# Will this change to a Trainium2 kernel pass its check?

The kernel runs 3 model parts in a row (bertb, ebf, cerebras) on the 8 cores of one Trainium2 chip. It is written with Tile and Bass and kept as a source tree under src/, which a build step joins into one file. The check builds it, runs it in the instruction-level simulator with the race detector on, and compares the outputs with a reference. The source before the change passes.

## The change

~~~diff
--- a/src/bertb/plan.py
+++ b/src/bertb/plan.py
@@ -41,7 +41,7 @@
         ("tmp1", [120, D], F32, 29952),
     ]
     return A.table(arena, A.WORK, A.END, first + over_xs + ffn)
-PE_PROJECT, PE_ATTEND, PE_VEC, PE_OUT, PE_NORM, PE_UP, PE_DOWN, PE_END = 0, 16, 19, 22, 24, 28, 52, 57
+PE_PROJECT, PE_ATTEND, PE_VEC, PE_OUT, PE_NORM, PE_UP, PE_DOWN, PE_END = 1, 17, 20, 23, 25, 29, 53, 58
 ATT = {"sc": 48, "mx": 48, "nm": 16, "rw": 16, "rc": 5, "st": 50, "ex": 50, "av": 50, "mv": 5}
 B_KQV, B_O, B_DOWN = 0, 576, 1344
 def units(ins):
--- a/src/common/consts.py
+++ b/src/common/consts.py
@@ -12,14 +12,14 @@
             ("vec_rows", [128, 3, 128], BF16, 3072),
             ("par", [128, 8], F32, 3840),
             ("pid", [128, 1], U32, 3872),
-            ("pid_f", [128, 1], F32, 3904),
+            ("id_row", [128, 2], BF16, 3904),
             ("bit", [128, 1], U32, 3936),
             ("stat", [128, 32], F32, 3968),
         ],
     )
 def load_id(nc, s, t):
-    nc.sync.dma_start(out=t["pid"][:], in_=bass.AP(nc.partition_id_tensor, 0, [[0, 128], [1, 1]])).then_inc(s.first["pid"], 16)
-def emit(nc, s, n, t):
+    nc.sync.dma_start(out=t["pid"][0:1], in_=bass.AP(nc.partition_id_tensor, 0, [[1, 1], [1, 1]])).then_inc(s.first["pid"], 16)
+def emit(nc, s, n, arena, t):
     nc.vector.memset(t["rows0"][:], 0.0).then_inc(s.dve, 1)
     nc.vector.memset(t["vec_rows"][:], 0.0).then_inc(s.dve, 1)
     nc.vector.memset(t["ones"][:], 1.0).then_inc(s.dve, 1)
@@ -31,15 +31,19 @@
         nc.gpsimd.affine_select(
             out=t[name][:], in_=t[name][:], compare_op=ALU.not_equal, fill=1.0, base=base, pattern=[[step, width]], channel_multiplier=1
         ).then_inc(s.pool, 1)
-    par, pid_f = t["par"], t["pid_f"]
+    par, row, bit = t["par"], t["id_row"], t["bit"]
     nc.vector.wait_ge(s.first["pid"], 16)
-    nc.vector.tensor_copy(pid_f[:], t["pid"][:]).then_inc(s.dve, 1)
-    nc.vector.tensor_scalar(t["bit"][:], t["pid"][:], 1, None, ALU.bitwise_and).then_inc(s.dve, 1)
+    nc.vector.tensor_copy(row[0:1, 0:1], t["pid"][0:1]).then_inc(s.dve, 1)
+    nc.vector.tensor_scalar(bit[0:1], t["pid"][0:1], 1, None, ALU.bitwise_and).then_inc(s.dve, 1)
     nc.vector.wait_ge(s.dve, n.dve + 6)
-    nc.vector.tensor_scalar(par[:, 2:3], pid_f[:], 0.5, None, ALU.is_gt).then_inc(s.dve, 1)
-    nc.vector.tensor_scalar(par[:, 3:4], pid_f[:], 6.5, None, ALU.is_lt).then_inc(s.dve, 1)
-    nc.vector.tensor_copy(par[:, 0:1], t["bit"][:]).then_inc(s.dve, 1)
-    nc.vector.wait_ge(s.dve, n.dve + 9)
-    nc.vector.tensor_scalar(par[:, 1:2], par[:, 0:1], -1.0, 1.0, ALU.mult, ALU.add).then_inc(s.dve, 1)
-    return n._replace(pool=n.pool + 4, dve=n.dve + 10)
+    nc.vector.tensor_copy(row[0:1, 1:2], bit[0:1]).then_inc(s.dve, 1)
+    nc.tensor.wait_ge(s.dve, n.dve + 7)
+    index = arena.bank(7, 128, 2)
+    nc.tensor.matmul(index, t["ones"][0:1, 0:128], row[0:1, :], start=True, stop=True).then_inc(s.pe, 1)
+    nc.vector.wait_ge(s.pe, n.pe + 1)
+    nc.vector.tensor_copy(par[:, 0:1], index[:, 1:2]).then_inc(s.dve, 1)
+    nc.vector.tensor_scalar(par[:, 1:2], index[:, 1:2], -1.0, 1.0, ALU.mult, ALU.add).then_inc(s.dve, 1)
+    nc.vector.tensor_scalar(par[:, 2:3], index[:, 0:1], 0.5, None, ALU.is_gt).then_inc(s.dve, 1)
+    nc.vector.tensor_scalar(par[:, 3:4], index[:, 0:1], 6.5, None, ALU.is_lt).then_inc(s.dve, 1)
+    return n._replace(pe=n.pe + 1, pool=n.pool + 4, dve=n.dve + 11)
 
--- a/src/schedule.py
+++ b/src/schedule.py
@@ -45,7 +45,7 @@
     load.first_act(k)
 def bertb(k, pid):
     nc, s, t = k.nc, k.s, k.t
-    n = consts.emit(nc, s, Counts(), t)
+    n = consts.emit(nc, s, Counts(), k.arena, t)
     load.first_pool(k)
     early = [u for u in k.u.values() if not u.after]
     stream.load(nc, s, early[:6])
~~~

## Review

The diff moves the core index from a 128-partition broadcast load to a one-partition load, and spreads it by a matmul into bank 7 in consts.emit. The first hunk of src/common/consts.py is the starting point. Which tiles, counts and waits surround the changed lines, and which instructions make up the dve counts?

~~~text
$ cat -n src/common/consts.py | sed -n '1,60p'
1	from concourse import bass
2	from src.common import arena as A
3	from src.common.types import ALU, BF16, F32, U32
4	def tensors(arena):
5	    return A.table(
6	        arena, A.CONST, A.DIAG,
7	        [
8	            ("ident", [128, 128], BF16, 0),
9	            ("flip", [128, 128], BF16, 256),
10	            ("ones", [128, 512], BF16, 512),
11	            ("vec", [128, 384], F32, 1536),
12	            ("vec_rows", [128, 3, 128], BF16, 3072),
13	            ("par", [128, 8], F32, 3840),
14	            ("pid", [128, 1], U32, 3872),
15	            ("pid_f", [128, 1], F32, 3904),
16	            ("bit", [128, 1], U32, 3936),
17	            ("stat", [128, 32], F32, 3968),
18	        ],
19	    )
20	def load_id(nc, s, t):
21	    nc.sync.dma_start(out=t["pid"][:], in_=bass.AP(nc.partition_id_tensor, 0, [[0, 128], [1, 1]])).then_inc(s.first["pid"], 16)
22	def emit(nc, s, n, t):
23	    nc.vector.memset(t["rows0"][:], 0.0).then_inc(s.dve, 1)
24	    nc.vector.memset(t["vec_rows"][:], 0.0).then_inc(s.dve, 1)
25	    nc.vector.memset(t["ones"][:], 1.0).then_inc(s.dve, 1)
26	    nc.vector.memset(t["par"][:, 4:5], -0.5).then_inc(s.dve, 1)
27	    nc.gpsimd.memset(t["ident"][:], 0.0).then_inc(s.pool, 1)
28	    nc.gpsimd.memset(t["flip"][:], 0.0).then_inc(s.pool, 1)
29	    nc.gpsimd.wait_ge(s.pool, n.pool + 2)
30	    for name, base, step, width in (("ident", 0, -1, 128), ("flip", -119, 1, 128)):
31	        nc.gpsimd.affine_select(
32	            out=t[name][:], in_=t[name][:], compare_op=ALU.not_equal, fill=1.0, base=base, pattern=[[step, width]], channel_multiplier=1
33	        ).then_inc(s.pool, 1)
34	    par, pid_f = t["par"], t["pid_f"]
35	    nc.vector.wait_ge(s.first["pid"], 16)
36	    nc.vector.tensor_copy(pid_f[:], t["pid"][:]).then_inc(s.dve, 1)
37	    nc.vector.tensor_scalar(t["bit"][:], t["pid"][:], 1, None, ALU.bitwise_and).then_inc(s.dve, 1)
38	    nc.vector.wait_ge(s.dve, n.dve + 6)
39	    nc.vector.tensor_scalar(par[:, 2:3], pid_f[:], 0.5, None, ALU.is_gt).then_inc(s.dve, 1)
40	    nc.vector.tensor_scalar(par[:, 3:4], pid_f[:], 6.5, None, ALU.is_lt).then_inc(s.dve, 1)
41	    nc.vector.tensor_copy(par[:, 0:1], t["bit"][:]).then_inc(s.dve, 1)
42	    nc.vector.wait_ge(s.dve, n.dve + 9)
43	    nc.vector.tensor_scalar(par[:, 1:2], par[:, 0:1], -1.0, 1.0, ALU.mult, ALU.add).then_inc(s.dve, 1)
44	    return n._replace(pool=n.pool + 4, dve=n.dve + 10)
~~~

The lines gave the count: four memsets (23-26) and lines 36-37 make six, so the new parity copy is the seventh and four par writes make eleven. The schedule.py hunk calls emit in bertb. What does bertb put before and after emit on each engine, and where do n.pe and the PE_ constants go?

~~~text
$ cat -n src/schedule.py | sed -n '1,80p'
1	from contextlib import ExitStack
2	from src.bertb import attend, ffn, load, norms, output, project
3	from src.bertb import plan as bertb_plan
4	from src.cerebras import attend as cer_attend
5	from src.cerebras import fold
6	from src.cerebras import load as cer_load
7	from src.cerebras import mlp as cer_mlp
8	from src.cerebras import out as cer_out
9	from src.cerebras import output as cer_output
10	from src.cerebras import plan as cer_plan
11	from src.cerebras import project as cer_project
12	from src.common import arena as A
13	from src.common import consts, exchange, sems, stream, vec
14	from src.common.kernel import Kernel
15	from src.common.types import BF16, Counts
16	from src.ebf import attend as ebf_attend
17	from src.ebf import gate, hand, merge, mlp, norm_in, taps
18	from src.ebf import load as ebf_load
19	from src.ebf import output as ebf_output
20	from src.ebf import plan as ebf_plan
21	from src.ebf import project as ebf_project
22	def run(tc, ins, outs):
23	    nc = tc.nc
24	    with ExitStack() as stack:
25	        arena = A.Arena(nc, stack)
26	        t = consts.tensors(arena) | bertb_plan.tensors(arena) | ebf_plan.tensors(arena) | cer_plan.tensors(arena)
27	        shapes = {"y0": [1280, 768], "y1": [768, 768], "y1_all": [256, 768], "xpad": [264, 768], "pbpad": [12, ebf_plan.PB]}
28	        dram = {name: nc.dram_tensor(f"{name}_rows", shape, BF16) for name, shape in shapes.items()}
29	        k = Kernel(nc, sems.alloc(tc), t, {}, arena, ins, dram)
30	        done = {(k.s.done, 1): [dram["y0"][:]], (k.s.done, 2): [dram["y1"][:]], (k.s.done, 3): [t["y2_all0"][:]]}
31	        rest = done[k.s.done, 4] = [x[:] for name, x in t.items() if name != "y2_all0"] + [arena.psum[:]]
32	        rest += [dram[x][:] for x in ("y1_all", "xpad", "pbpad")]
33	        with tc.tile_critical(name="stack", done=done):
34	            first_loads(k)
35	            pid = nc.sync.partition_id()
36	            k.u.update(stream.place(arena, bertb_plan.units(ins) + ebf_plan.units(ins, dram["pbpad"], pid) + cer_plan.units(ins, pid)))
37	            rest += [u.tensor[:] for u in k.u.values()]
38	            n = bertb(k, pid)
39	            n = ebf(k, n, pid)
40	            cerebras(k, n, pid)
41	        store(tc, outs, dram, t, pid)
42	def first_loads(k):
43	    consts.load_id(k.nc, k.s, k.t)
44	    load.first_sync(k)
45	    load.first_act(k)
46	def bertb(k, pid):
47	    nc, s, t = k.nc, k.s, k.t
48	    n = consts.emit(nc, s, Counts(), t)
49	    load.first_pool(k)
50	    early = [u for u in k.u.values() if not u.after]
51	    stream.load(nc, s, early[:6])
52	    load.rows_sync(k)
53	    load.own_sync(k, pid)
54	    stream.load(nc, s, early[6:])
55	    vec.load(nc, s, k.ins, t["vec_rows"])
56	    cer_load.columns(k, pid)
57	    ebf_load.position_bias(k)
58	    n = project.frames(k, n)
59	    n = project.emit(k, n)
60	    n = project.half_of_b(k, n)
61	    n = attend.emit(k, n)
62	    n = ffn.pads(k, n)
63	    n = attend.send_segs(k, n)
64	    n = attend.send_rest(k, n)
65	    padded = n.pool
66	    n = ffn.zero_rows(k, n)
67	    load.late_sync(k)
68	    ebf_load.rows(k, n.pool)
69	    ffn.residual(k)
70	    n = vec.transpose(nc, s, n, k.arena, t["vec_rows"], t["ident"], t["vec"], 4)
71	    n = ffn.project(k, n, padded)
72	    exchange.grant(k, "kv_free", pe=n.pe)
73	    stream.load(nc, s, [u for u in k.u.values() if 0 < u.after <= ebf_plan.PE_ATTEND])
74	    n = norms.norm_a(k, n)
75	    n = taps.gate(k, n)
76	    n = taps.merge(k, n)
77	    before_up = n
78	    ffn.up(k, n)
79	    n = ffn.down(k, before_up)
80	    n = norms.norm_m1(k, n, bertb_plan.PE_DOWN + 1)
~~~

Schedule line 48 starts emit from Counts(), and in lines 70-80 vec.transpose takes and returns n, exchange.grant gets n.pe and a stream filter compares after with ebf_plan.PE_ATTEND, so pe counts are both threaded and planned. Hazard one: a fixed PE number that was not moved by one. Which lines of src/ define or use PE_ names or a literal pe count?

~~~text
$ grep -rnE 'PE_[A-Z]+|\.after|pe=[0-9]|s\.pe, [0-9]' src
src/ebf/hand.py:22:    op.then_inc(s.pe, 1)
src/ebf/mlp.py:38:        accumulate(nc, ps, [(weights(c), t["h2T"][:, c, :]) for c in range(6)], after=free).then_inc(s.pe, 1)
src/ebf/mlp.py:56:    op.then_inc(s.pe, 1)
src/ebf/project.py:17:        accumulate(nc, ps, [(w.tensor[:, c, 128 * m : 128 * m + 128], t["haT"][:, c, :]) for c in range(6)], after=free).then_inc(s.pe, 1)
src/ebf/project.py:38:        accumulate(nc, ps, [(t["ha_own"][:, c, :], w.tensor[:, c, part]) for c in range(6)], start=False).then_inc(s.pe, 1)
src/ebf/project.py:66:        accumulate(nc, ps, [(w.tensor[:, c, 128 * m : 128 * m + 128], t["haT"][:, c, :]) for c in range(6)], after=free).then_inc(s.pe, 1)
src/ebf/merge.py:15:            op.then_inc(s.pe, 1)
src/ebf/merge.py:28:        accumulate(nc, ps, [(weights(c), near(t["mixT1"][:, c, :])) for c in range(6)], after=free).then_inc(s.pe, 1)
src/ebf/merge.py:54:        op.then_inc(s.pe, 1)
src/ebf/merge.py:72:    op.then_inc(s.pe, 1)
src/ebf/gate.py:25:        accumulate(nc, ps, [(weights(c), t["hgT"][:, c, :]) for c in range(6)], after=free).then_inc(s.pe, 1)
src/ebf/gate.py:34:    accumulate(k.nc, k.arena.bank(4, 128, LOC), [(ones, k.t["uT"][:, c, :]) for c in range(12)]).then_inc(k.s.pe, 1)
src/ebf/gate.py:49:    accumulate(nc, var, [(t["sq"][:, c, :], t["ones"][:, 0:1]) for c in range(12)]).then_inc(s.pe, 1)
src/ebf/gate.py:60:    accumulate(nc, rstd, [(t["ones_f"][0:LOC, :], t["diag_g"][:])]).then_inc(s.pe, 1)
src/ebf/plan.py:7:PE_NORM = before.PE_END
src/ebf/plan.py:8:PE_KEYS = PE_NORM + 2
src/ebf/plan.py:9:PE_VALUES = PE_KEYS + 6
src/ebf/plan.py:10:PE_GATE = PE_VALUES + 2
src/ebf/plan.py:11:PE_QUERIES = PE_GATE + 26
src/ebf/plan.py:12:PE_SCALE = PE_QUERIES + 6
src/ebf/plan.py:13:PE_ATTEND = PE_SCALE + 1
src/ebf/plan.py:14:PE_PROJECT = PE_ATTEND + 7
src/ebf/plan.py:15:PE_MERGE = PE_PROJECT + 8
src/ebf/plan.py:16:PE_NORM_M = PE_MERGE + 4
src/ebf/plan.py:17:PE_UP = PE_NORM_M + 3
src/ebf/plan.py:18:PE_DOWN = PE_UP + 12
src/ebf/plan.py:19:PE_HAND = PE_DOWN + 1
src/ebf/plan.py:20:PE_END = PE_HAND + 2
src/ebf/plan.py:69:        Unit("ebf_k", [128, 6, D], by_chunks(w("k", 0, D), 3), PE_VALUES),
src/ebf/plan.py:70:        Unit("ebf_v", [128, 6, D], by_chunks(w("v", 0, D), 3), PE_GATE),
src/ebf/plan.py:73:        out.append(Unit(f"ebf_in{b}", [128, 6, D], by_chunks(w("in", D * b, D * b + D), 3), PE_GATE + done))
src/ebf/plan.py:74:    out.append(Unit("ebf_q", [128, 6, D], by_chunks(w("q", 0, D), 3), PE_SCALE))
src/ebf/plan.py:78:        out.append(Unit(f"ebf_bias{b}", [LOC, 6, D], parts[0:2], PE_ATTEND + 2 + 4 * b, parts[2]))
src/ebf/plan.py:80:        out.append(Unit(f"ebf_out{b}", [128, 6, D], by_chunks(rows("out", D * b, D * b + D), 3), PE_PROJECT))
src/ebf/plan.py:81:    out.append(Unit("ebf_o", [128, 6, D], by_chunks(w("o", 0, D), 3), PE_MERGE))
src/ebf/plan.py:83:        out.append(Unit(f"ebf_merge{b}", [128, 6, D], by_chunks(rows("merge", D * b, D * b + D), 3), PE_NORM_M))
src/ebf/plan.py:85:        out.append(Unit(f"ebf_up{b}", [128, 6, D], by_chunks(w("mup", D * b, D * b + D), 3), PE_UP + 6 * b + 6))
src/ebf/plan.py:87:        out.append(Unit(f"ebf_down{b}", [128, 6, D], by_chunks(rows("mdown", D * b, D * b + D), 3), PE_HAND))
src/ebf/conv.py:12:    op.then_inc(s.pe, 1)
src/ebf/conv.py:27:    op.then_inc(s.pe, 1)
(94 lines in all)
~~~

Lines 7-20 of src/ebf/plan.py build each of that plan's numbers from PE_END of the preceding plan, so those shift with it; the list stopped at 40 of 94 lines, leaving src/bertb unshown. Which lines of src/bertb use the PE_ names, waits on s.pe, or arena banks, and does any hold a literal?

~~~text
$ grep -rnE 'PE_[A-Z]+|s\.pe, [a-z0-9]*[^1)]|bank\(|first_mm|wait_ge\(s\.pe' src/bertb
src/bertb/project.py:3:from src.bertb.plan import B_KQV, PE_ATTEND
src/bertb/project.py:45:            nc.scalar.wait_ge(s.pe, pe)
src/bertb/project.py:48:            nc.vector.wait_ge(s.pe, pe)
src/bertb/project.py:63:        ps = k.arena.bank(4 + g % 4, 128, size)
src/bertb/project.py:67:        nc.vector.wait_ge(s.pe, n.pe + done + g + 1)
src/bertb/project.py:68:        nc.scalar.wait_ge(s.pe, n.pe + done + g + 1)
src/bertb/project.py:88:        ps = k.arena.bank(4 + c % 2, 128, 128, 128 * i)
src/bertb/project.py:92:    nc.scalar.wait_ge(s.pe, n.pe + c + 1)
src/bertb/project.py:93:    v = k.arena.bank(4 + c % 2, 128, size).rearrange("p (i h c) -> p i h c", i=tiles, h=2)
src/bertb/project.py:100:    nc.gpsimd.wait_ge(s.pe, PE_ATTEND)
src/bertb/plan.py:44:PE_PROJECT, PE_ATTEND, PE_VEC, PE_OUT, PE_NORM, PE_UP, PE_DOWN, PE_END = 0, 16, 19, 22, 24, 28, 52, 57
src/bertb/plan.py:54:        out.append(Unit(f"bertb_wo{h}", [128, 4, D], [(lo, a), (hi, b)], PE_NORM))
src/bertb/plan.py:57:        out.append(Unit(f"bertb_up{b}", [128, 6, 768], by_chunks(src, 3), PE_UP + 6 * b + 6))
src/bertb/plan.py:60:        out.append(Unit(f"bertb_down{b}", [128, 6, D], by_chunks(src, 3), PE_DOWN + b + 2))
src/bertb/ffn.py:2:from src.bertb.plan import ATT, B_DOWN, B_O, PE_VEC
src/bertb/ffn.py:12:    return [k.arena.bank(bank, 64, 384, row0=64 * b) for b in range(2)]
src/bertb/ffn.py:14:    k.nc.gpsimd.wait_ge(k.s.pe, PE_VEC)
src/bertb/ffn.py:54:        ps, free = k.arena.bank(h % 4, 128, LOC), (s.act, n.act + h - 3) if h >= 4 else None
src/bertb/ffn.py:57:        nc.scalar.wait_ge(s.pe, n.pe + h + 1)
src/bertb/attend.py:17:def mix_bank(c):
src/bertb/attend.py:24:    ps = k.arena.bank(j % 3, m, n)
src/bertb/attend.py:42:    row = k.arena.bank(mix_bank(c), 1, m, 128 * u, row0=64)
src/bertb/attend.py:47:    k.nc.scalar.copy(k.t[f"q{head}"][64:65, q0 : q0 + nq], k.arena.bank(mix_bank(c), 1, nq, row0=64)).then_inc(k.s.att["rc"], 1)
src/bertb/attend.py:55:    accumulate(nc, k.arena.bank(3 + e % 3, 128, nq), [(keys, queries)], after=(att["ex"], e - 2) if e >= 3 else None).then_inc(att["st"], 1)
src/bertb/attend.py:62:    nc.scalar.activation(out=k.t["pt"][:, e % RING, 0:nq], in_=k.arena.bank(3 + e % 3, 128, nq), func=ACT.Exp).then_inc(att["ex"], 1)
src/bertb/attend.py:69:        nc, k.arena.bank(mix_bank(c), 128, nq), [(values, exps)], start=i == 0, stop=i == N_KEY - 1, after=(att["ex"], e + 1)
src/bertb/attend.py:77:    nc.scalar.activation(out=t["rinv"][:, 0:nq], in_=k.arena.bank(mix_bank(c), 64, nq, row0=64), func=ACT.Ln).then_inc(s.act, 1)
src/bertb/attend.py:85:    num, rinv = k.arena.bank(mix_bank(c), 64, nq), t["rinv"][:, 0:nq]
src/bertb/attend.py:125:    nc.scalar.wait_ge(s.pe, n.pe)
src/bertb/attend.py:126:    nc.vector.wait_ge(s.pe, n.pe)
src/bertb/load.py:3:from src.bertb.plan import B_DOWN, B_O, PE_OUT
src/bertb/load.py:27:    nc.sync.wait_ge(s.pe, PE_OUT)
src/bertb/norms.py:23:    x1, x0 = pair(k.arena, 2, 120), k.arena.bank(0, 128, 384)
src/bertb/norms.py:24:    nc.vector.wait_ge(s.pe, n.pe - 1)
src/bertb/norms.py:27:    nc.vector.wait_ge(s.pe, n.pe)
src/bertb/norms.py:36:    nc.vector.wait_ge(s.pe, n.pe + 1)
src/bertb/norms.py:38:    nc.scalar.wait_ge(s.pe, n.pe + 2)
src/bertb/norms.py:47:        nc.vector.wait_ge(s.pe, n.pe + 3 + b)
src/bertb/norms.py:58:    nc.vector.wait_ge(s.pe, pe)
src/bertb/norms.py:68:    ps = k.arena.bank(4, 128, 384)
(41 lines in all)
~~~

The grep showed PE_ uses at project.py 100, ffn.py 14 and load.py 27, all by name; project.py line 63 takes bank 4 + g % 4, hence bank 7 at g = 3. Hazard two: that matmul may overwrite bank 7 before the new par reads. What orders it, and where do the s.pe and s.dve waits in project.py take their numbers?

~~~text
$ cat -n src/bertb/project.py | sed -n '1,80p'
1	from concourse import bass
2	from src.bertb.config import HALF, HEAD, SEG0, T
3	from src.bertb.plan import B_KQV, PE_ATTEND
4	from src.common.mm import accumulate
5	from src.common.types import ACT, ALU
6	CHUNKS = ((0, 512), (512, 512), (1024, 256))
7	SELECT = 8
8	def frames(k, n):
9	    nc, s, t = k.nc, k.s, k.t
10	    nc.gpsimd.wait_ge(s.pool, n.pool)
11	    for name in ("qa", "ka", "kb", "qb"):
12	        nc.gpsimd.memset(t[name][64:128, :], 0.0).then_inc(s.pool, 1)
13	    nc.gpsimd.wait_ge(s.pool, n.pool + 4)
14	    for head in range(2):
15	        nc.gpsimd.memset(t["vab"][:, :, head, HEAD:], 1.0).then_inc(s.pool, 1)
16	    nc.gpsimd.wait_ge(s.pool, n.pool + 6)
17	    for name in ("ka", "kb"):
18	        nc.gpsimd.memset(t[name][64:65, :], 1.0).then_inc(s.pool, 1)
19	    return n._replace(pool=n.pool + 8)
20	def select(k, n):
21	    nc, s, par = k.nc, k.s, k.t["par"]
22	    rows = k.t["rows0"][0:1, B_KQV : B_KQV + 576].rearrange("p (i c) -> p i c", i=3)
23	    nc.vector.wait_ge(s.first["row"], 48)
24	    nc.vector.wait_ge(s.dve, n.dve)
25	    for i, (w, p) in enumerate([(rows, 1)] + [(k.t["wkqv"][:, i], 128) for i in range(3)]):
26	        if i:
27	            nc.vector.wait_ge(s.first["w" + "kqv"[i - 1]], 16)
28	        nc.vector.tensor_scalar(w[:, :, 0:64], w[:, :, 0:64], par[0:p, 1:2], None, ALU.mult).then_inc(s.dve, 1)
29	        nc.vector.wait_ge(s.dve, n.dve + 2 * i + 1)
30	        nc.vector.scalar_tensor_tensor(w[:, :, 0:64], w[:, :, 128:192], par[0:p, 0:1], w[:, :, 0:64], ALU.mult, ALU.add).then_inc(s.dve, 1)
31	def transposes(k, n, lo, hi):
32	    nc, s, t = k.nc, k.s, k.t
33	    for i in range(lo, hi):
34	        bank = i % 4
35	        nc.tensor.wait_ge(s.first[f"x{i // 2}"], 16)
36	        if i >= 4:
37	            nc.tensor.wait_ge(s.act if i % 2 else s.dve, (n.act if i % 2 else n.dve) + evacs(i - 4))
38	        for c in range(6):
39	            op = nc.tensor.transpose(k.arena.bank16(bank, 128, 128, 128 * c), t["xs"][:, i, 128 * c : 128 * c + 128], t["ident"][:])
40	        op.then_inc(s.pe, 1)
41	        src = k.arena.bank16(bank, 128, 768).rearrange("p (c q) -> p c q", c=6)
42	        dst = t["xT"][:, :, 128 * i : 128 * i + 128]
43	        pe = n.pe + i + 2 * (i // 4) + 1
44	        if i % 2:
45	            nc.scalar.wait_ge(s.pe, pe)
46	            nc.scalar.copy(dst, src).then_inc(s.act, 1)
47	        else:
48	            nc.vector.wait_ge(s.pe, pe)
49	            nc.vector.tensor_copy(dst, src).then_inc(s.dve, 1)
50	def evacs(i):
51	    return i // 2 + 1 + 2 * (i // 4) + (SELECT if i % 2 == 0 and i >= 4 else 0)
52	def chunk(k, n, c):
53	    nc, s, t = k.nc, k.s, k.t
54	    lo, size = CHUNKS[c]
55	    done = min(4 * c + 4, 10)
56	    for j in range(2):
57	        g = 2 * c + j
58	        if c == 0:
59	            nc.tensor.wait_ge(s.dve, n.dve + 2 + 4 + 2 * j)
60	        if j == 0:
61	            nc.tensor.wait_ge(s.act, n.act + done // 2 + g)
62	            nc.tensor.wait_ge(s.dve, n.dve + done // 2 + g + (SELECT if c else 0))
63	        ps = k.arena.bank(4 + g % 4, 128, size)
64	        accumulate(nc, ps, [(t["wkqv"][:, j, i, 0:128], t["xT"][:, i, lo : lo + size]) for i in range(6)], stop=False)
65	        bias = t["rows0"][:, B_KQV + 192 * j : B_KQV + 192 * j + 128]
66	        accumulate(nc, ps, [(bias, t["ones"][:, 0:size])], start=False).then_inc(s.pe, 1)
67	        nc.vector.wait_ge(s.pe, n.pe + done + g + 1)
68	        nc.scalar.wait_ge(s.pe, n.pe + done + g + 1)
69	        a, b = (t["ka"], t["kb"]) if j == 0 else (t["qa"], t["qbn"])
70	        scale = 0.125 if j else 1.0
71	        nc.vector.tensor_scalar(a[0:64, lo : lo + size], ps[0:64], scale, None, ALU.mult).then_inc(s.dve, 1)
72	        nc.scalar.activation(out=b[0:64, lo : lo + size], in_=ps[64:128], func=ACT.Copy, scale=scale).then_inc(s.act, 1)
73	def emit(k, n):
74	    k.nc.tensor.wait_ge(k.s.pool, 4)
75	    for c in range(3):
76	        transposes(k, n, 4 * c, min(4 * c + 4, 10))
77	        if c == 0:
78	            select(k, n._replace(dve=n.dve + 2))
79	        chunk(k, n, c)
80	    return n._replace(pe=n.pe + 16, act=n.act + 11, dve=n.dve + 11 + SELECT)
~~~

At g = 3 the matmul follows lines 61-62, whose chunk-1 dve target lies above the eleven of emit, so hazard two closes if no earlier bank 7 user exists. Hazard three: absolute counts and other readers of par, pid or pid_f. Where does src/ name those tiles, or wait for a literal number on dve, pe or pool?

~~~text
$ grep -rnE '"(par|pid|pid_f|bit|id_row)"|par\[|(dve|pe|pool|act)"?\]?, [0-9]+\)|(dve|pe|pool|act)=[0-9]|, n\.pool\b.*[0-9]\)$|padded|norm_m1\(|dve, [A-Z]' src
src/ebf/norm_in.py:9:    norm.stats(nc, s, n.dve, n.pool, halves(x), t["stat"], LOC, 16, EPS, t["par"], shift=False)
src/ebf/norm_in.py:10:    norm.apply(nc, s, n.dve + 3, n.pool + 2, t["xhat"][:], x, t["stat"], LOC, 16)
src/ebf/hand.py:13:    norm.stats(nc, s, n.dve, n.pool, halves(x), t["stat"], m, 0, EPS, t["par"], shift=False)
src/ebf/hand.py:14:    norm.apply(nc, s, n.dve + 3, n.pool + 2, t["xhat3"][:], x, t["stat"], m, 0)
src/ebf/hand.py:22:    op.then_inc(s.pe, 1)
src/ebf/hand.py:24:    nc.vector.tensor_copy(t["hand_own"][:].rearrange("p c q -> p (c q)"), k.arena.bank16(0, 128, 6 * m)).then_inc(s.dve, 1)
src/ebf/mlp.py:11:    norm.stats(nc, s, n.dve, n.pool, x, t["stat"], OWN, 0, EPS, t["par"], shift=False)
src/ebf/mlp.py:12:    norm.apply(nc, s, n.dve + 3, n.pool + 2, halves(t["xhat2"][:]), x, t["stat"], OWN, 0)
src/ebf/mlp.py:14:    nc.scalar.copy(halves(t["x2"][:]), x).then_inc(s.act, 1)
src/ebf/mlp.py:38:        accumulate(nc, ps, [(weights(c), t["h2T"][:, c, :]) for c in range(6)], after=free).then_inc(s.pe, 1)
src/ebf/mlp.py:40:        nc.scalar.activation(out=t["hid1T"][:, h, 0:OWN], in_=ps, func=ACT.Silu, bias=bias[h]).then_inc(s.act, 1)
src/ebf/mlp.py:56:    op.then_inc(s.pe, 1)
src/ebf/mlp.py:59:    nc.vector.tensor_copy(t["y1"][:, 0:384], pair(k.arena, 6, OWN)[:, 0]).then_inc(s.dve, 1)
src/ebf/mlp.py:61:    nc.scalar.copy(t["y1"][:, 384:], pair(k.arena, 6, OWN)[:, 1]).then_inc(s.act, 1)
src/ebf/project.py:17:        accumulate(nc, ps, [(w.tensor[:, c, 128 * m : 128 * m + 128], t["haT"][:, c, :]) for c in range(6)], after=free).then_inc(s.pe, 1)
src/ebf/project.py:21:            nc.scalar.activation(out=dst, in_=own(ps), func=ACT.Identity, bias=bias[m]).then_inc(s.act, 1)
src/ebf/project.py:24:            nc.vector.tensor_scalar(dst, own(ps), bias[m], None, ALU.add).then_inc(s.dve, 1)
src/ebf/project.py:31:    nc.vector.tensor_copy(t["ha_own"][:, :, 0:OWN].rearrange("p c (g q) -> p c g q", g=3), t["haT"][:].rearrange("p c (g q) -> p c g q", g=3)[:, :, :, 4:36]).then_inc(s.dve, 1)
src/ebf/project.py:38:        accumulate(nc, ps, [(t["ha_own"][:, c, :], w.tensor[:, c, part]) for c in range(6)], start=False).then_inc(s.pe, 1)
src/ebf/project.py:40:    nc.vector.tensor_copy(t["value_own"][:, 0:384], pair(k.arena, 6, OWN)[:, 0]).then_inc(s.dve, 1)
src/ebf/project.py:42:    nc.scalar.copy(t["value_own"][:, 384:], pair(k.arena, 6, OWN)[:, 1]).then_inc(s.act, 1)
src/ebf/project.py:66:        accumulate(nc, ps, [(w.tensor[:, c, 128 * m : 128 * m + 128], t["haT"][:, c, :]) for c in range(6)], after=free).then_inc(s.pe, 1)
src/ebf/project.py:68:        nc.scalar.activation(out=t["qT"][:, m, 0:LOC], in_=ps, func=ACT.Identity, bias=bias[m], scale=0.125).then_inc(s.act, 1)
src/ebf/merge.py:15:            op.then_inc(s.pe, 1)
src/ebf/merge.py:18:    nc.vector.tensor_copy(flat(0), k.arena.bank16(0, 128, 3 * LOC)).then_inc(s.dve, 1)
src/ebf/merge.py:20:    nc.scalar.copy(flat(1), k.arena.bank16(1, 128, 3 * LOC)).then_inc(s.act, 1)
src/ebf/merge.py:28:        accumulate(nc, ps, [(weights(c), near(t["mixT1"][:, c, :])) for c in range(6)], after=free).then_inc(s.pe, 1)
src/ebf/merge.py:32:            nc.scalar.activation(out=dst, in_=ps, func=ACT.Identity, bias=bias[m]).then_inc(s.act, 1)
src/ebf/merge.py:35:            nc.vector.tensor_scalar(dst, ps, bias[m], None, ALU.add).then_inc(s.dve, 1)
src/ebf/merge.py:39:        nc.vector.tensor_scalar(t["pairT"][:, :, edge], t["pairT"][:, :, edge], t["par"][:, side : side + 1], None, ALU.mult).then_inc(s.dve, 1)
src/ebf/merge.py:54:        op.then_inc(s.pe, 1)
src/ebf/merge.py:58:            nc.scalar.copy(out, k.arena.bank(g, 128, 4 * OWN).rearrange("p (c q) -> p c q", c=4)).then_inc(s.act, 1)
src/ebf/merge.py:61:            nc.vector.tensor_copy(out, k.arena.bank(g, 128, 4 * OWN).rearrange("p (c q) -> p c q", c=4)).then_inc(s.dve, 1)
src/ebf/merge.py:72:    op.then_inc(s.pe, 1)
src/ebf/gate.py:25:        accumulate(nc, ps, [(weights(c), t["hgT"][:, c, :]) for c in range(6)], after=free).then_inc(s.pe, 1)
src/ebf/gate.py:28:        nc.scalar.activation(out=dst, in_=ps, func=ACT.Gelu_apprx_tanh, bias=bias[h]).then_inc(s.act, 1)
src/ebf/gate.py:34:    accumulate(k.nc, k.arena.bank(4, 128, LOC), [(ones, k.t["uT"][:, c, :]) for c in range(12)]).then_inc(k.s.pe, 1)
src/ebf/gate.py:40:    nc.vector.tensor_scalar(t["mean_g"][:], k.arena.bank(4, 128, LOC), 1.0 / CH, None, ALU.mult).then_inc(s.dve, 1)
src/ebf/gate.py:42:    nc.vector.tensor_tensor(t["cT"][:], t["uT"][:], everywhere(t["mean_g"][:]), ALU.subtract).then_inc(s.dve, 1)
src/ebf/gate.py:44:    nc.vector.tensor_tensor(t["sq"][:], t["cT"][:], t["cT"][:], ALU.mult).then_inc(s.dve, 1)
(216 lines in all)
~~~

The list stopped at 40 of 216 lines and did not reach the literal waits; src/ebf/merge.py line 39 reads par by side. Schedule lines 43-53 place loaders around emit, and the earlier list put PE_OUT in src/bertb/load.py line 27. What literal counts do those loaders wait for, and do their queues depend on pid or on the tensor engine?

~~~text
$ cat -n src/bertb/load.py | sed -n '1,60p'
1	from concourse import bass
2	from src.bertb.config import D, SEG0, SEGS, WIN
3	from src.bertb.plan import B_DOWN, B_O, PE_OUT
4	def first_act(k):
5	    for i, name in enumerate("kqv"):
6	        w = k.ins[f"bertb_w_{name}"][:, :].rearrange("(k p) n -> p k n", p=128)
7	        k.nc.scalar.dma_start(out=k.t["wkqv"][:, i], in_=w).then_inc(k.s.first[f"w{name}"], 16)
8	def first_pool(k):
9	    k.nc.gpsimd.wait_ge(k.s.dve, 1)
10	    for i, name in enumerate("kqv"):
11	        b = bass.AP(k.ins[f"bertb_b_{name}"], 0, [[192, 1], [1, 192]])
12	        k.nc.gpsimd.dma_start(out=k.t["rows0"][0:1, 192 * i : 192 * i + 192], in_=b).then_inc(k.s.first["row"], 16)
13	def first_sync(k):
14	    nc, s = k.nc, k.s
15	    tiles = k.ins["bertb_x"][:, :].rearrange("(t p) d -> p t d", p=128)
16	    for i in range(5):
17	        nc.sync.dma_start(out=k.t["xs"][:, 2 * i : 2 * i + 2, :], in_=tiles[:, 2 * i : 2 * i + 2, :]).then_inc(s.first[f"x{i}"], 16)
18	def rows_sync(k):
19	    nc, s = k.nc, k.s
20	    nc.sync.wait_ge(s.dve, 1)
21	    for col, name in ((B_O, "bertb_b_o"), (B_DOWN, "bertb_b_down")):
22	        nc.sync.dma_start(out=k.t["rows0"][0:1, col : col + D], in_=bass.AP(k.ins[name], 0, [[D, 1], [1, D]])).then_inc(s.first["rows0"], 16)
23	    for i, name in enumerate(("bertb_g_m", "bertb_b_m")):
24	        nc.sync.dma_start(out=k.t["gm_bm"][:, i, :], in_=bass.AP(k.ins[name], 0, [[0, 120], [1, D]])).then_inc(s.first["bcast"], 16)
25	def late_sync(k):
26	    nc, s = k.nc, k.s
27	    nc.sync.wait_ge(s.pe, PE_OUT)
28	    for i, name in enumerate(("bertb_g_m", "bertb_b_m")):
29	        for b in range(2):
30	            src = bass.AP(k.ins[name], 384 * b, [[0, 64], [1, 384]])
31	            nc.sync.dma_start(out=k.t["gm_bm0"][64 * b : 64 * b + 64, i, :], in_=src).then_inc(s.first["bcast0"], 16)
32	def own_sync(k, pid):
33	    nc, s, x, own, pad = k.nc, k.s, k.ins["bertb_x"], k.t["own"], k.dram["xpad"]
34	    last = SEG0 + 256 * (SEGS - 1) - 4
35	    nc.sync.dma_start(out=pad[0:260, :], in_=x[last : last + 260, :]).then_inc(s.first["xpad"], 16)
36	    nc.sync.dma_start(out=pad[260:264, :], in_=x[0:4, :]).then_inc(s.first["xpad"], 16)
37	    nc.sync.dma_start(out=own[0:64, 0, :], in_=x[bass.ds(pid * 64, 64), :]).then_inc(s.first["own"], 16)
38	    for g in range(2):
39	        nc.sync.dma_start(out=own[WIN * g : WIN * g + WIN, 1, :], in_=x[bass.ds(pid * 32 + (SEG0 + 256 * g - 4), WIN), :]).then_inc(s.first["own"], 16)
40	    nc.sync.wait_ge(s.first["xpad"], 32)
41	    nc.sync.dma_start(out=own[2 * WIN : 3 * WIN, 1, :], in_=pad[bass.ds(pid * 32, WIN), :]).then_inc(s.first["own"], 16)
~~~

Lines 9 and 20 wait for dve 1, the unmoved rows0 memset, and line 27 takes PE_OUT, now 23; lines 9 and 20 do not wait on the index matmul, while the count at line 27 includes it. Schedule line 70 passes n to vec.transpose and line 55 calls vec.load. Which literal dve count guards vec_rows, which banks does the transpose take, and how many pe increments does it make?

~~~text
$ cat -n src/common/vec.py | sed -n '1,60p'
1	from concourse import bass
2	COLUMNS = [
3	    ("bertb_b_up", 24), ("ebf_g_a", 6), ("ebf_b_a", 6), ("ebf_g_g", 6), ("ebf_b_g", 6), ("ebf_b_q", 6), ("ebf_b_k", 6),
4	    ("ebf_b_in", 24), ("ebf_b_o", 6), ("ebf_b_out", 6), ("bertb_g_a", 6), ("bertb_b_a", 6), ("ebf_g_m", 6), ("ebf_b_m", 6), (None, 8),
5	    ("ebf_g_s", 12), ("ebf_b_s", 12), ("ebf_taps", 84), ("ebf_b_mup", 12), (None, 8),
6	    ("ebf_merge_taps", 36), ("cerebras_g_a", 12), ("cerebras_b_a", 12), ("cerebras_g_m", 12), ("cerebras_b_m", 12),
7	    ("cerebras_b_q", 2), ("cerebras_b_k", 2), ("cerebras_b_up", 6), (None, 34),
8	]
9	BY_CORE = ("cerebras_b_q", "cerebras_b_k")
10	N_DMA = sum(name is not None for name, _ in COLUMNS) - len(BY_CORE)
11	def column(name):
12	    c = 0
13	    for other, n in COLUMNS:
14	        if other == name:
15	            return c
16	        c += n
17	    raise KeyError(name)
18	def load(nc, s, ins, rows):
19	    nc.sync.wait_ge(s.dve, 2)
20	    for name, n in COLUMNS:
21	        if name and name not in BY_CORE:
22	            c = column(name)
23	            nc.sync.dma_start(out=rows[c % 128 : c % 128 + n, c // 128, :], in_=bass.AP(ins[name], 0, [[128, n], [1, 128]])).then_inc(
24	                s.first["vec"], 16
25	            )
26	def transpose(nc, s, n, arena, rows, ident, vec, bank):
27	    nc.tensor.wait_ge(s.first["vec"], 16 * N_DMA)
28	    nc.tensor.wait_ge(s.first["vec2"], 64)
29	    for i in range(3):
30	        nc.tensor.transpose(arena.bank16(bank, 128, 128, 128 * i), rows[:, i, :], ident[:]).then_inc(s.pe, 1)
31	    nc.vector.wait_ge(s.pe, n.pe + 3)
32	    nc.vector.tensor_copy(vec[:], arena.bank16(bank, 128, 384)).then_inc(s.dve, 1)
33	    return n._replace(pe=n.pe + 3, dve=n.dve + 1)
~~~

Line 19 waits for dve 2, the unmoved vec_rows memset of consts.py line 24; transpose makes three pe increments and takes its counts from n, bank 4 at schedule line 70. Still open are literal waits elsewhere, the cerebras counts and readers of the removed pid_f. Which waits in src/ take a literal, a constant or a bare name, and where do pid_f and before. stand?

~~~text
$ grep -rnE 'wait_ge\((k\.|nc\.)?s\.(dve|pe|act|pool), *([0-9A-Z]|[a-z_]+\.[A-Z]|[a-z_]+\))|pid_f|"pid"|"bit"|before\.|import.*before|(after|free|pe|dve)=\(s\.(dve|pe|act|pool), [0-9A-Z]|DVE_' src
src/ebf/hand.py:19:    nc.tensor.wait_ge(s.dve, dve)
src/ebf/mlp.py:18:    nc.tensor.wait_ge(s.dve, dve)
src/ebf/mlp.py:30:    nc.tensor.wait_ge(s.dve, dve)
src/ebf/plan.py:2:from src.bertb import plan as before
src/ebf/plan.py:7:PE_NORM = before.PE_END
src/ebf/conv.py:8:    nc.tensor.wait_ge(s.dve, dve)
src/ebf/conv.py:21:    nc.tensor.wait_ge(s.dve, dve)
src/ebf/load.py:10:    nc.sync.wait_ge(s.pool, pool)
src/common/norm.py:15:    nc.gpsimd.wait_ge(s.dve, dve)
src/common/norm.py:21:    nc.gpsimd.wait_ge(s.pool, pool)
src/common/norm.py:25:    nc.vector.wait_ge(s.dve, dve)
src/common/norm.py:26:    nc.vector.wait_ge(s.pool, pool)
src/common/consts.py:14:            ("pid", [128, 1], U32, 3872),
src/common/consts.py:15:            ("pid_f", [128, 1], F32, 3904),
src/common/consts.py:16:            ("bit", [128, 1], U32, 3936),
src/common/consts.py:21:    nc.sync.dma_start(out=t["pid"][:], in_=bass.AP(nc.partition_id_tensor, 0, [[0, 128], [1, 1]])).then_inc(s.first["pid"], 16)
src/common/consts.py:34:    par, pid_f = t["par"], t["pid_f"]
src/common/consts.py:35:    nc.vector.wait_ge(s.first["pid"], 16)
src/common/consts.py:36:    nc.vector.tensor_copy(pid_f[:], t["pid"][:]).then_inc(s.dve, 1)
src/common/consts.py:37:    nc.vector.tensor_scalar(t["bit"][:], t["pid"][:], 1, None, ALU.bitwise_and).then_inc(s.dve, 1)
src/common/consts.py:39:    nc.vector.tensor_scalar(par[:, 2:3], pid_f[:], 0.5, None, ALU.is_gt).then_inc(s.dve, 1)
src/common/consts.py:40:    nc.vector.tensor_scalar(par[:, 3:4], pid_f[:], 6.5, None, ALU.is_lt).then_inc(s.dve, 1)
src/common/consts.py:41:    nc.vector.tensor_copy(par[:, 0:1], t["bit"][:]).then_inc(s.dve, 1)
src/common/exchange.py:10:        k.nc.gpsimd.wait_ge(k.s.pe, pe)
src/common/exchange.py:12:        k.nc.gpsimd.wait_ge(k.s.dve, dve)
src/common/sems.py:18:FIRST = ("pid", "wk", "wq", "wv", "x0", "x1", "x2", "x3", "x4", "vec", "row", "rows0", "xpad", "own", "bcast", "bcast0", "pbpad", "row1", "row2", "vec2", "xs2", "ebf_bias0", "ebf_bias1")
src/common/vec.py:19:    nc.sync.wait_ge(s.dve, 2)
src/cerebras/plan.py:6:from src.ebf import plan as before
src/cerebras/plan.py:7:PE_PROJECT = before.PE_END
src/cerebras/fold.py:38:    nc.vector.wait_ge(s.pe, pe)
src/bertb/project.py:45:            nc.scalar.wait_ge(s.pe, pe)
src/bertb/project.py:48:            nc.vector.wait_ge(s.pe, pe)
src/bertb/project.py:74:    k.nc.tensor.wait_ge(k.s.pool, 4)
src/bertb/project.py:100:    nc.gpsimd.wait_ge(s.pe, PE_ATTEND)
src/bertb/ffn.py:14:    k.nc.gpsimd.wait_ge(k.s.pe, PE_VEC)
src/bertb/ffn.py:37:    nc.tensor.wait_ge(s.pool, pool)
src/bertb/attend.py:123:    nc.tensor.wait_ge(s.pool, 12)
src/bertb/load.py:9:    k.nc.gpsimd.wait_ge(k.s.dve, 1)
src/bertb/load.py:20:    nc.sync.wait_ge(s.dve, 1)
src/bertb/load.py:27:    nc.sync.wait_ge(s.pe, PE_OUT)
(42 lines in all)
~~~

The printed lines show pid_f in consts.py alone, cerebras/plan.py chained through before.PE_END, and dve literals of 1 and 2; two of 42 lines stayed hidden. The new call arena.bank(7, 128, 2) and the stream's use of after remain open. How does the arena shape a bank, how does stream turn after into a wait or a placement, and how does accumulate order its operands?

~~~text
$ grep -rnE 'def (bank|bank16|table|pair|place|load|accumulate)\b|psum|PSUM|\.matmul\(|\.after|slot|Unit\(|class |row0|after: |wait_ge\(s\.pe' src/common
src/common/mm.py:1:def accumulate(nc, out, pairs, start=True, stop=True, after=None):
src/common/mm.py:3:        op = nc.tensor.matmul(out, lhsT, rhs, start=start and i == 0, stop=stop and i == len(pairs) - 1)
src/common/mm.py:9:        k.nc.tensor.matmul(k.arena.bank(bank, 128, 512), k.t["ident"][:], k.t["ones"][:], start=True, stop=True)
src/common/mm.py:10:def pair(arena, bank, m):
src/common/transpose.py:2:def to_psum(nc, s, arena, x, ident, m, banks):
src/common/arena.py:12:class Arena:
src/common/arena.py:16:        self.psum = nc.alloc_psum_tensor("psum", [128, 8 * BANK], F32)
src/common/arena.py:17:        self.psum16 = self.psum[:].bitcast(BF16)
src/common/arena.py:18:    def place(self, name, shape, dtype, offset):
src/common/arena.py:21:    def bank(self, b, rows, cols, lo=0, row0=0):
src/common/arena.py:22:        return self.psum[row0 : row0 + rows, b * BANK + lo : b * BANK + lo + cols]
src/common/arena.py:23:    def bank16(self, b, rows, cols, lo=0):
src/common/arena.py:24:        return self.psum16[0:rows, 2 * b * BANK + lo : 2 * b * BANK + lo + cols]
src/common/arena.py:25:def table(arena, base, limit, rows):
src/common/stream.py:5:class Unit(NamedTuple):
src/common/stream.py:14:class Placed(NamedTuple):
src/common/stream.py:19:    after: int
src/common/stream.py:21:def place(arena, units):
src/common/stream.py:28:def load(nc, s, units):
src/common/stream.py:30:        if p.after:
src/common/stream.py:31:            nc.sync.wait_ge(s.pe, p.after)
src/common/tables.py:4:def load(k, name):
src/common/sems.py:3:class Sems(NamedTuple):
src/common/types.py:10:class Counts(NamedTuple):
src/common/vec.py:18:def load(nc, s, ins, rows):
src/common/vec.py:31:    nc.vector.wait_ge(s.pe, n.pe + 3)
src/common/kernel.py:2:class Kernel(NamedTuple):
~~~

Schedule line 36 places the units, and lines 50 and 73 filter them by after. How does src/cerebras/plan.py, which takes before.PE_END at line 7, derive its further PE numbers, and does any of its units carry a fixed after number?

~~~text
$ cat -n src/cerebras/plan.py | sed -n '1,70p'
1	from concourse import bass
2	from src.common import arena as A
3	from src.common.stream import Unit, by_chunks
4	from src.common.types import BF16, F32
5	from src.cerebras.config import COLS, D, HID, T
6	from src.ebf import plan as before
7	PE_PROJECT = before.PE_END
8	PE_ATTEND = PE_PROJECT + 6
9	PE_OUT = PE_ATTEND + 9
10	PE_NORM = PE_OUT + 2
11	PE_UP = PE_NORM + 4
12	PE_DOWN = PE_UP + 6
13	PE_SUM = PE_DOWN + 8
14	PE_END = PE_SUM + 2
15	B_V, B_O, B_DOWN = 0, 256, 448
16	def tensors(arena):
17	    return A.table(
18	        arena, A.WORK, A.END,
19	        [
20	            ("hx", [128, 6, T], BF16, 0),
21	            ("ba2", [128, 12], BF16, 35488),
22	            ("bqk2", [128, 4], F32, 35520),
23	            ("rows2", [128, 640], BF16, 9632),
24	            ("kc", [128, 2, T], BF16, 10912),
25	            ("qa2", [128, T], BF16, 11936),
26	            ("qb_raw", [128, T], BF16, 12448),
27	            ("qb2", [128, 128], BF16, 12960),
28	            ("vc", [128, 2, T], BF16, 13216),
29	            ("mask", [128, 3, T], BF16, 28448),
30	            ("prob2", [128, 3, T], BF16, 14240),
31	            ("prob2T", [128, 3, 2, 128], BF16, 15776),
32	            ("mix_own", [128, 384], BF16, 17312),
33	            ("xs2", [128, 2, COLS], BF16, 18080),
34	            ("row_own", [128, 2, COLS + 12], BF16, 18848),
35	            ("soft", [128, 8], F32, 19680),
36	            ("mix_all", [128, 8, 384], BF16, 19712),
37	            ("row_all", [128, 8, 2, COLS + 12], BF16, 25856),
38	            ("xhat4", [128, 2, D], BF16, 32416),
39	            ("y2_all0", [128, D], BF16, 32416),
40	            ("y2_all1", [128, D], BF16, 35488),
41	            ("h4T", [128, 12, T], BF16, 38560),
42	            ("hid4T", [128, 6, T], BF16, 44704),
43	            ("part", [128, 2, D], BF16, 47776),
44	            ("sum_all", [128, 8, 2, COLS], BF16, 53920),
45	            ("y2", [128, 2, COLS], BF16, 60064),
46	        ],
47	    )
48	def units(ins, pid):
49	    heads = slice(None)
50	    out = []
51	    for i, name in enumerate("kqv"):
52	        w = ins[f"cerebras_w_{name}"]
53	        a = w[:, bass.ds(pid % 2 * 256, 128)].rearrange("(k p) n -> p k n", p=128)
54	        b = w[:, 128:256].rearrange("(k p) n -> p k n", p=128)
55	        parts = [((heads, heads, slice(0, 128)), a), ((heads, heads, slice(128, 256)), b)]
56	        out.append(Unit(f"cerebras_{name}", [128, 12, 256], parts, PE_PROJECT + 2 * i + 2))
57	    rows = lambda name: ins[f"cerebras_w_{name}"][:, :].rearrange("(k p) n -> p k n", p=128)
58	    out.append(Unit("cerebras_o", [128, 12, COLS], by_chunks(rows("o"), 6), PE_NORM))
59	    for b in range(2):
60	        out.append(Unit(f"cerebras_up{b}", [128, 6, HID], by_chunks(rows("up")[:, 6 * b : 6 * b + 6], 3), PE_DOWN))
61	    for b in range(2):
62	        out.append(Unit(f"cerebras_down{b}", [128, 6, 768], by_chunks(rows("down")[:, :, 768 * b : 768 * b + 768], 3), PE_SUM))
63	    return out
~~~

The cerebras numbers are sums from before.PE_END, and each unit there takes a number built on them; arena.bank is a slice of psum; stream.py 30-31 waits on s.pe for after when nonzero. Hazard one still wants the planned numbers matched against threaded counts past project.emit. How many pe increments does half_of_b add, and does the pool wait at line 100 then equal the shifted PE_ATTEND?

~~~text
$ cat -n src/bertb/project.py | sed -n '81,125p'
81	def values(k, n, c):
82	    nc, s, t = k.nc, k.s, k.t
83	    lo, size = CHUNKS[c]
84	    tiles = size // 128
85	    if c == 2:
86	        nc.tensor.wait_ge(s.act, n.act + 1)
87	    for i in range(tiles):
88	        ps = k.arena.bank(4 + c % 2, 128, 128, 128 * i)
89	        accumulate(nc, ps, [(t["xT"][:, j, lo + 128 * i : lo + 128 * i + 128], t["wkqv"][:, 2, j, 0:128]) for j in range(6)], stop=False)
90	        op = accumulate(nc, ps, [(t["ones"][:, 0:128], t["rows0"][:, B_KQV + 384 : B_KQV + 512])], start=False)
91	    op.then_inc(s.pe, 1)
92	    nc.scalar.wait_ge(s.pe, n.pe + c + 1)
93	    v = k.arena.bank(4 + c % 2, 128, size).rearrange("p (i h c) -> p i h c", i=tiles, h=2)
94	    nc.scalar.copy(t["vab"][:, 4 * c : 4 * c + tiles, :, 0:HEAD], v).then_inc(s.act, 1)
95	def half_of_b(k, n):
96	    nc, s, par = k.nc, k.s, k.t["par"]
97	    nc.gpsimd.wait_ge(s.pool, n.pool)
98	    nc.gpsimd.memset(k.t["qbn"][:, T:], 0.0).then_inc(s.pool, 1)
99	    nc.gpsimd.wait_ge(s.act, n.act)
100	    nc.gpsimd.wait_ge(s.pe, PE_ATTEND)
101	    nc.gpsimd.wait_ge(s.pool, n.pool + 1)
102	    tokens = k.t["qbn"][:, 0:SEG0].rearrange("p (r q) -> p r q", r=8)
103	    halves = k.t["qb"][0:64, :], k.t["send"][0:64].rearrange("p r q -> p (r q)")[:, 0 : 8 * HALF]
104	    for half, out in enumerate(halves):
105	        keep = par[0:64, 1 - half : 2 - half]
106	        first = out[:, 0:256].rearrange("p (r q) -> p r q", r=8)
107	        nc.gpsimd.tensor_scalar(first, tokens[:, :, 32 * half : 32 * half + 32], keep, None, ALU.mult).then_inc(s.pool, 1)
108	        segs = out[:, 256:].rearrange("p (w q) -> p w q", w=24)
109	        nc.gpsimd.tensor_scalar(segs, windows(k.t["qbn"], SEG0 - 4 + 20 * half, 20), keep, None, ALU.mult).then_inc(s.pool, 1)
110	    nc.gpsimd.wait_ge(s.pool, n.pool + 5)
111	    nc.gpsimd.tensor_tensor(halves[0], halves[0], halves[1], ALU.add).then_inc(s.pool, 1)
112	    return n._replace(pool=n.pool + 6)
113	def windows(tensor, first, width):
114	    rows, cols = tensor.shape
115	    return bass.AP(tensor, first, [[cols, rows], [32, 24], [1, width]])
~~~

Lines 95-112 showed that half_of_b makes no pe increment; by lines 31-80, ten transpose groups and six chunk groups, each raising pe once, give with the index matmul 1 + 10 + 6 = 17, equal to the shifted PE_ATTEND at line 100. That closes the count there. Does the check on the changed kernel confirm that no hazard fires?

## Verdict

1. The change loads the core index into one partition, copies index and parity to id_row, spreads both through a matmul with ones into bank 7, and writes par from there. pe gains one, dve ends at eleven.
2. Inputs: previously DVE read pid after its DMA wait (consts.py 35). That wait remains. Four memsets, one copy and one bitwise_and satisfy dve 6, the parity copy is the seventh, and the tensor engine waits for 7, covering ones and id_row[0:1]. DVE then waits for pe 1.
3. Bank 7: project.py takes it at g = 3. Before g = 2, line 62 waits for dve 11 + 4 + 2 + 8 = 25, above the last index read at eleven. Transposes use banks 0-3. Closed.
4. PE counts: 1 + 10 + 6 = 17 equals PE_ATTEND (project.py 100). ebf/plan.py 7-20 and cerebras/plan.py 7-14 derive from PE_END; stream.py 31 waits on those numbers. The printed uses in bertb are named or threaded through n; norms and attend were not read in full, a small open point.
5. Literal dve waits: load.py 9 and 20 and vec.py 19 need 1 and 2, the unmoved memsets. Select waits for 11 + 2 (project.py 24, 78), after par.
6. Blocking: schedule.py 42-48 puts no printed tensor work before the matmul, and the pid DMA waits for nothing, so no cycle appears. Values 0 to 7 are exact in BF16. It likely passes.

Forecast: passes.

## The check

~~~text
tile_stack_bertb_ebf_cerebras.py: 44 modules, 2094 lines
Relative error of output 0 in the simulator: 3.541e-03
Relative error of output 1 in the simulator: 5.658e-03
Relative error of output 2 in the simulator: 6.468e-03
1 passed
~~~

## What the pass rests on

The check passed on all three outputs, which confirms the answer but not the cause. The new read of bank 7 by DVE rests on the wait for pe 1 in consts.py. Which failure would a missing producer wait raise first, so how does the library report an unwritten read against a race?

~~~text
$ grep -rnE 'uninitialized|RaceCondition|potentially conflicting' lib/concourse
(library or docs, not printed)
~~~

Of the changed consts.py only the lines in the diff have been printed. Which exact lines stand around the matmul and the DVE wait in the changed consts.py, and does each occur once?

~~~text
$ cat -n src/common/consts.py | sed -n '20,50p'
20	def load_id(nc, s, t):
21	    nc.sync.dma_start(out=t["pid"][0:1], in_=bass.AP(nc.partition_id_tensor, 0, [[1, 1], [1, 1]])).then_inc(s.first["pid"], 16)
22	def emit(nc, s, n, arena, t):
23	    nc.vector.memset(t["rows0"][:], 0.0).then_inc(s.dve, 1)
24	    nc.vector.memset(t["vec_rows"][:], 0.0).then_inc(s.dve, 1)
25	    nc.vector.memset(t["ones"][:], 1.0).then_inc(s.dve, 1)
26	    nc.vector.memset(t["par"][:, 4:5], -0.5).then_inc(s.dve, 1)
27	    nc.gpsimd.memset(t["ident"][:], 0.0).then_inc(s.pool, 1)
28	    nc.gpsimd.memset(t["flip"][:], 0.0).then_inc(s.pool, 1)
29	    nc.gpsimd.wait_ge(s.pool, n.pool + 2)
30	    for name, base, step, width in (("ident", 0, -1, 128), ("flip", -119, 1, 128)):
31	        nc.gpsimd.affine_select(
32	            out=t[name][:], in_=t[name][:], compare_op=ALU.not_equal, fill=1.0, base=base, pattern=[[step, width]], channel_multiplier=1
33	        ).then_inc(s.pool, 1)
34	    par, row, bit = t["par"], t["id_row"], t["bit"]
35	    nc.vector.wait_ge(s.first["pid"], 16)
36	    nc.vector.tensor_copy(row[0:1, 0:1], t["pid"][0:1]).then_inc(s.dve, 1)
37	    nc.vector.tensor_scalar(bit[0:1], t["pid"][0:1], 1, None, ALU.bitwise_and).then_inc(s.dve, 1)
38	    nc.vector.wait_ge(s.dve, n.dve + 6)
39	    nc.vector.tensor_copy(row[0:1, 1:2], bit[0:1]).then_inc(s.dve, 1)
40	    nc.tensor.wait_ge(s.dve, n.dve + 7)
41	    index = arena.bank(7, 128, 2)
42	    nc.tensor.matmul(index, t["ones"][0:1, 0:128], row[0:1, :], start=True, stop=True).then_inc(s.pe, 1)
43	    nc.vector.wait_ge(s.pe, n.pe + 1)
44	    nc.vector.tensor_copy(par[:, 0:1], index[:, 1:2]).then_inc(s.dve, 1)
45	    nc.vector.tensor_scalar(par[:, 1:2], index[:, 1:2], -1.0, 1.0, ALU.mult, ALU.add).then_inc(s.dve, 1)
46	    nc.vector.tensor_scalar(par[:, 2:3], index[:, 0:1], 0.5, None, ALU.is_gt).then_inc(s.dve, 1)
47	    nc.vector.tensor_scalar(par[:, 3:4], index[:, 0:1], 6.5, None, ALU.is_lt).then_inc(s.dve, 1)
48	    return n._replace(pe=n.pe + 1, pool=n.pool + 4, dve=n.dve + 11)
~~~

The lookup showed race_detector.pyi naming RaceCondition and bass_interp_rust.pyi holding an on-by-default uninitialized check, without showing which speaks first. Lines 43-44 of consts.py show the wait for pe 1 directly ahead of the first index read. Does removing line 43 alone make the read at line 44 fail, and under which name?

Line 43 of src/common/consts.py guards the DVE reads of index in bank 7: DVE goes on only after the index matmul at line 42 has raised pe. Without it, DVE passes from the copy at line 39 to line 44 at once, while the tensor engine must still see dve 7 and run the matmul. The printed lines show no other DVE wait between them, so line 44 should read bank 7 before it has been written, and the run likely stops there on unwritten PSUM.

~~~diff
--- a/src/common/consts.py
+++ b/src/common/consts.py
@@ -40,7 +40,6 @@
     nc.tensor.wait_ge(s.dve, n.dve + 7)
     index = arena.bank(7, 128, 2)
     nc.tensor.matmul(index, t["ones"][0:1, 0:128], row[0:1, :], start=True, stop=True).then_inc(s.pe, 1)
-    nc.vector.wait_ge(s.pe, n.pe + 1)
     nc.vector.tensor_copy(par[:, 0:1], index[:, 1:2]).then_inc(s.dve, 1)
     nc.vector.tensor_scalar(par[:, 1:2], index[:, 1:2], -1.0, 1.0, ALU.mult, ALU.add).then_inc(s.dve, 1)
     nc.vector.tensor_scalar(par[:, 2:3], index[:, 0:1], 0.5, None, ALU.is_gt).then_inc(s.dve, 1)
~~~

The build succeeds and the run fails at the DVE copy into par[:, 0:1] of consts.py, likely as an uninitialized read of PSUM bank 7, otherwise as a RaceCondition between that read and the matmul.

~~~text
tile_stack_bertb_ebf_cerebras.py: 44 modules, 2093 lines
E   concourse.bass_interp.WorkerFailure: Worker process crashed during simulation: 1 (exit code 1), 2 (exit code 1), 3 (exit code 1), 4 (exit code 1), 5 (exit code 1), 6 (exit code 1), 7 (exit code 1), 8 (exit code 1)
E   Worker 1 raised RuntimeError: Attempt to read data for psum tensor psum (id: 1) accessed memory that's uninitialized [len(self.mem_ids) = 1]
E   caused by RuntimeError: in instruction I-265: OpDebugInfo(OpDebugInfoData { op_name: None, tensorizer_id: None, filename: Some("tile_stack_bertb_ebf_cerebras.py"), lineno: Some(1391), bass_funcname: Some("common_consts__emit"), kernel_name: Some("test_tile_stack_bertb_ebf_cerebras:timed_kernel"), 
E   (The other workers' errors are in this exception's `raised`, and on stderr.)
1 failed
~~~

## Why

In src/common/consts.py, the changed emit copies the core index and its parity into id_row on DVE. The tensor engine waits for s.dve at n.dve + 7, then a matmul writes both into bank 7 and raises s.pe. DVE waits for s.pe at n.pe + 1 before writing par from that bank. With only this last wait removed, the build succeeded and the run failed: worker 1 reported an uninitialized read of psum, in emit. The runs do not isolate the shift of the PE_ numbers by one, the wait for dve 7, or the later reuse of bank 7 in src/bertb/project.py.

In the versions that passed, each DVE read in emit of bytes from a DMA or a matmul followed a wait on a semaphore that producer raised; without the s.pe wait the run failed.

Read before the verdict: src/common/consts.py:1-60, src/schedule.py:1-80, src/bertb/project.py:1-80, src/bertb/load.py:1-60, src/common/vec.py:1-60, src/cerebras/plan.py:1-70, src/bertb/project.py:81-125.
